# Will this change to a Trainium2 kernel pass its check?

The kernel runs 3 model parts in a row (opt, t5dec, granited) on the 8 cores of one Trainium2 chip. It is written with Tile and Bass and kept as a source tree under src/, which a build step joins into one file. The check builds it, runs it in the instruction-level simulator with the race detector on, and compares the outputs with a reference. The source before the change passes.

## The change

~~~diff
--- a/src/common/residual.py
+++ b/src/common/residual.py
@@ -3,8 +3,8 @@
 from src.common.kit import ALU, BF16, F32, G, J, KT, P, by_feature
 from src.common.project import accumulate
 from src.common.weave import Soon
-SCATTER = {"a": 7.0, "b": 9.0, "c": 10.0}
-GATHER = {"a": 9.0, "b": 13.0, "c": 14.0}
+SCATTER = {"a": 8.0, "b": 11.0, "c": 12.0}
+GATHER = {"a": 10.0, "b": 15.0, "c": 16.0}
 def send_sums(kit, grp, m, w, c=0):
     arena = kit.arena
     rows = kit.boxes.rows(grp, c)
--- a/src/common/stream.py
+++ b/src/common/stream.py
@@ -42,9 +42,6 @@
         for n in names:
             self.open += self.held.pop(n)
             del self.views[n]
-    def extend(self, offsets):
-        self.open += range(len(self.offsets), len(self.offsets) + len(offsets))
-        self.offsets = self.offsets + offsets
     def slot(self):
         k = self.open.pop(0)
         self.held.setdefault(self.name, []).append(k)
--- a/src/granited/layer.py
+++ b/src/granited/layer.py
@@ -3,7 +3,7 @@
 from src.granited import attention, cache, ffn, residual, weights
 from src.granited.config import B, HT, LAYERS
 from src.granited.consts import Consts
-GATHER = 5.5
+GATHER = 6.5
 class Granite:
     def __init__(self, kit, first_gain):
         self.kit, self.c, self.g, self.first_gain = kit, Consts(kit), weights.gains(kit), first_gain
--- a/src/granited/residual.py
+++ b/src/granited/residual.py
@@ -47,7 +47,7 @@
         kit.flip(tp[:B, m * P : (m + 1) * P], own16[:, m * B : (m + 1) * B])
     mine = arena.tile("g_mine", [B, 2 * P], BF16)
     nc.vector.tensor_copy(out=mine[:].rearrange("b (p m) -> b m p", m=2), in_=tp[:B, : 2 * P].rearrange("b (m p) -> b m p", m=2))
-    rows = kit.boxes.rows_tiles[0][:B, :]
+    rows = kit.boxes.full_tiles[1][:B, :]
     kit.exchange.gather(rows, mine[:], "R b f -> S b (R f)")
     nc.sync.dma_start(out=out, in_=rows)
 
--- a/src/layout.py
+++ b/src/layout.py
@@ -21,8 +21,6 @@
         plan[name] = [base + k * size for k in range(slots)]
         base += size * slots
     return base
-def slots(base, end):
-    return [base + 2 * SLOT * k for k in range((end - base) // (2 * SLOT))]
 def plan():
     out = {}
     boxes = stack(out, 0, CONSTS)
@@ -35,7 +33,7 @@
     tail = stack(out, later, t5.RINGS)
     end = stack(out, tail, opt.TAIL)
     assert stack(out, tail, GRANITED) <= end
-    out["w"] = slots(-(-end // 32) * 32, LIMIT)
-    out["w_more"] = slots(early, tail) + slots(source, shared)
+    weights = -(-end // 32) * 32
+    out["w"] = [weights + 2 * SLOT * k for k in range((LIMIT - weights) // (2 * SLOT))]
     return out
 
--- a/src/schedule.py
+++ b/src/schedule.py
@@ -54,7 +54,9 @@
         opt_weights.plan_up(kit, 1)
         opt_weights.plan_down(kit, 1)
         t5_weights.plan_layer(kit)
+        t5_weights.plan_feed(kit, LEAD)
         granite_weights.plan(kit)
+        t5_weights.plan_feed(kit, TAIL)
     def run(self):
         kit, w = self.kit, self.kit.weaver
         kit.stream.window(4, None)
@@ -115,7 +117,6 @@
         for c in (1, 2):
             yield from collect.send(kit, CHUNK, self.late[c - 1], [(0, CHUNK.n, y0[c * P : (c + 1) * P, :], box.rows_tiles[c][:])], after)
         yield lambda: TAIL in self.t5.finished
-        kit.stream.extend(kit.arena.plan["w_more"])
         b16 = collect.rounded(kit, TAIL, self.t5.finished[TAIL], 4)
         yield from collect.send(kit, TAIL, b16, [(0, TAIL.n, y1[LEAD.total :, :], box.out_tile[LEAD.total :, :])])
 
--- a/src/t5dec/ffn.py
+++ b/src/t5dec/ffn.py
@@ -6,10 +6,12 @@
     slots = grp.slots(h)
     hid = arena.tile("t_hid", [P, HT, n], BF16, slot)
     for m in range(HT):
-        yield from kit.stream.need(f"t5gu{m}")
+        name = f"t5gu{m}{grp.name}"
+        yield from kit.stream.need(name)
         acc = arena.acc()
-        for a, w in enumerate(kit.stream.get(f"t5gu{m}")):
+        for a, w in enumerate(kit.stream.get(name)):
             feature_major(kit, grp.tokens(acc[:, a * n : (a + 1) * n]), w, 0, slots)
+        kit.stream.free(name)
         g = arena.tile("t_gate", [P, n], F32)
         nc.scalar.activation(out=g[:], in_=acc[:, :n], func=ACT.Gelu_apprx_tanh)
         nc.vector.tensor_tensor(out=hid[:, m, :], in0=g[:], in1=acc[:, n : 2 * n], op=ALU.mult)
--- a/src/t5dec/layer.py
+++ b/src/t5dec/layer.py
@@ -58,10 +58,9 @@
         self.passed("w_cq", "w_co")
         h = yield from self.normed(grp, "g_m")
         hid = yield from ffn.hidden(kit, grp, h, int(not lead))
-        self.passed(*(f"gu{m}" for m in range(HT)))
-        downs = [f"t5d{m}" for m in range(0, HT, 2)]
+        downs = [f"t5d{m}{grp.name}" for m in range(0, HT, 2)]
         yield from s.need(*downs)
         yield from self.added(grp, [hid[:, m, :] for m in range(HT)], [w for n in downs for w in s.get(n)])
-        self.passed(*(f"d{m}" for m in range(0, HT, 2)))
+        s.free(*downs)
         self.finished[grp] = self.x[grp]
 
--- a/src/t5dec/weights.py
+++ b/src/t5dec/weights.py
@@ -31,8 +31,9 @@
     s.plan("t5w_o", 1, lambda: output(kit, kit.ins["t5dec_w_o"]))
     s.plan("t5w_cq", 1, lambda: square(kit, kit.ins["t5dec_w_cq"]))
     s.plan("t5w_co", 1, lambda: output(kit, kit.ins["t5dec_w_co"]))
+def plan_feed(kit, grp):
     for m in range(HT):
-        s.plan(f"t5gu{m}", 1, lambda m=m: gate_up(kit, m))
+        kit.stream.plan(f"t5gu{m}{grp.name}", 1, lambda m=m: gate_up(kit, m))
     for m in range(0, HT, 2):
-        s.plan(f"t5d{m}", 1, lambda m=m: down(kit, m))
+        kit.stream.plan(f"t5d{m}{grp.name}", 1, lambda m=m: down(kit, m))
 
~~~

## Review

The diff changes the stream's slot list, the T5 feed weights, the SCATTER, GATHER and granite GATHER values and the tile behind the granite gather in src/granited/residual.py. Question: how does src/common/stream.py hand out, hold and free slots, and which waits guard a refill?

~~~text
$ cat -n src/common/stream.py | sed -n '1,80p'
1	from src.common.exchange import AFTER
2	from src.common.kit import BF16, P
3	SLOT = 4096
4	RUN, RUN_LONG = 512, 1024
5	LANES = 3
6	FREELY = 1000
7	SECONDS = 3.6
8	class Stream:
9	    def __init__(self, kit):
10	        self.kit = kit
11	        self.offsets = kit.arena.plan["w"]
12	        self.open, self.held, self.views, self.due = list(range(len(self.offsets))), {}, {}, {}
13	        self.lanes = [kit.tc.alloc_semaphore(f"lane{n}") for n in range(LANES)]
14	        self.loads, self.clock, self.run, self.queue = 0, 0.0, RUN, []
15	        self.budget, self.pending, self.after = FREELY, 0, None
16	    def plan(self, name, slots, load):
17	        self.queue.append((name, slots, load))
18	    def hold(self):
19	        self.budget = 0
20	    def window(self, loads, after):
21	        self.budget, self.after = loads, after
22	    def loader(self):
23	        while self.queue:
24	            name, slots, load = self.queue.pop(0)
25	            self.pending = slots
26	            if slots:
27	                yield lambda: len(self.open) >= slots and self.budget >= slots
28	            self.budget, self.pending = self.budget - slots, 0
29	            self.name = name
30	            self.views[name] = load()
31	            self.due[name] = self.clock
32	            yield
33	    def need(self, *names):
34	        names_left = [n for n, _, _ in self.queue]
35	        last = max((names_left.index(n) + 1 for n in names if n in names_left), default=0)
36	        self.budget = max(self.budget, sum(slots for _, slots, _ in self.queue[:last]) + self.pending)
37	        yield lambda: all(n in self.views for n in names)
38	        yield max(0.0, max(self.due[n] for n in names) - self.kit.weaver.now)
39	    def get(self, name):
40	        return self.views[name]
41	    def free(self, *names):
42	        for n in names:
43	            self.open += self.held.pop(n)
44	            del self.views[n]
45	    def extend(self, offsets):
46	        self.open += range(len(self.offsets), len(self.offsets) + len(offsets))
47	        self.offsets = self.offsets + offsets
48	    def slot(self):
49	        k = self.open.pop(0)
50	        self.held.setdefault(self.name, []).append(k)
51	        return self.kit.arena.place(f"w{k}", self.offsets[k], [P, SLOT], BF16)
52	    def fill(self, tile, moves):
53	        sync = self.kit.nc.sync
54	        lane = self.lanes[self.loads % LANES]
55	        self.loads += 1
56	        self.clock = max(self.clock, self.kit.weaver.now) + SECONDS
57	        with self.kit.tc.tile_critical(name=f"load{self.loads}", done={(lane, 16 * len(moves)): [tile]}) as section:
58	            for out, src in moves:
59	                sync.dma_start(out=out, in_=src).then_inc(lane, 16)
60	        if self.after is not None:
61	            self.kit.tc.add_manual_dep(section, self.after.ins.name, AFTER, reason="loads wait for the exchange")
62	    def flat(self, src):
63	        n, tile = src.shape[1], self.slot()
64	        ways = max(1, min(2, n // self.run))
65	        runs = [t.rearrange("p (r n) -> p r n", n=n if ways == 1 else self.run) for t in (tile[:, :n], src)]
66	        self.fill(tile, [[r[:, a::ways, :] for r in runs] for a in range(ways)])
67	        return tile[:, :n]
68	    def blocks(self, src):
69	        _, a, n = src.shape
70	        tile = self.slot()
71	        view = tile[:, : a * n].rearrange("p (a n) -> p a n", n=n)
72	        self.fill(tile, [[t[:, :, at : min(at + self.run, n)] for t in (view, src)] for at in range(0, n, self.run)])
73	        return view
~~~

Slots are handed out in queue order by loader(), from self.open, and free() returns them; lines 42 to 44 raise a key error on a name not held. Hazards so far: loader head-of-line blocking, slot reuse, the new gather tile, the raised SCATTER and GATHER values. Question: what do the fibers in the second half of schedule.py wait on, and what does the extend call at the old line 118 wait on?

~~~text
$ cat -n src/schedule.py | sed -n '80,150p'
80	        yield
81	        yield from self.t5.mem.task()
82	    def late_constants(self):
83	        yield 60.0
84	        self.granite = Granite(self.kit, self.vectors["granite"][:, 0, :])
85	    def critical(self):
86	        kit, opt = self.kit, self.opt
87	        yield from opt.chain(0)
88	        self.x0 = collect.rounded(kit, CHUNK, opt.result[0], 0)
89	        yield lambda: opt.done[1, "attended"] == 3
90	        t, g = self.t5, self.granite
91	        t.enter(self.x0)
92	        kit.weaver.add(TAIL_GROUP, t.task(TAIL))
93	        yield from t.task(LEAD)
94	        a16 = collect.rounded(kit, LEAD, t.finished[LEAD], 1)
95	        yield lambda: self.late is not None
96	        kit.weaver.add(KEYS, g.keys())
97	        kit.weaver.add(KEYS, self.small_rows(a16))
98	        yield from g.task(a16, kit.outs[2][:, :])
99	    def small_rows(self, a16):
100	        box = self.kit.boxes.out_tile[: LEAD.total, :]
101	        yield from collect.send(self.kit, LEAD, a16, [(0, LEAD.n, self.kit.outs[1][: LEAD.total, :], box)])
102	        yield 6.0
103	        self.granite.own(box)
104	    late = None
105	    def outputs(self):
106	        kit, opt, box = self.kit, self.opt, self.kit.boxes
107	        y0, y1 = kit.outs[0], kit.outs[1]
108	        yield lambda: len(opt.result) == 3
109	        self.late = [collect.rounded(kit, CHUNK, opt.result[c], 1 + c) for c in (1, 2)]
110	        used = kit.exchange.used
111	        yield lambda: kit.exchange.used > used + 2
112	        after = kit.exchange.arrived
113	        spans = [(0, LEAD.n, y0[: LEAD.total, :], box.full_tiles[2][: LEAD.total, :]), (LEAD.n, TAIL.n, y0[LEAD.total : P, :], box.full_tiles[2][LEAD.total :, :])]
114	        yield from collect.send(kit, CHUNK, self.x0, spans, after)
115	        for c in (1, 2):
116	            yield from collect.send(kit, CHUNK, self.late[c - 1], [(0, CHUNK.n, y0[c * P : (c + 1) * P, :], box.rows_tiles[c][:])], after)
117	        yield lambda: TAIL in self.t5.finished
118	        kit.stream.extend(kit.arena.plan["w_more"])
119	        b16 = collect.rounded(kit, TAIL, self.t5.finished[TAIL], 4)
120	        yield from collect.send(kit, TAIL, b16, [(0, TAIL.n, y1[LEAD.total :, :], box.out_tile[LEAD.total :, :])])
~~~

T5 TAIL runs at TAIL_GROUP beside LEAD, then granite follows LEAD; w_more came only after TAIL finished. TAIL feed loads now sit behind all granite loads. Question: how many w slots exist, and what lies where in the plan?

~~~text
$ cat -n src/layout.py | sed -n '1,60p'
1	from src.common.consts import CONSTS
2	from src.common.mailbox import BOXES
3	from src.common.stream import SLOT
4	from src.granited.plan import RINGS as GRANITED
5	from src.opt import plan as opt
6	from src.t5dec import plan as t5
7	LIMIT = 212_700
8	KB = 1024
9	SHARED = [
10	    ("row", 4 * KB, 2),
11	    ("x_out", KB // 2, 5),
12	    ("n_sq", KB, 2),
13	    ("n_t", KB, 2),
14	    ("n_stat", 128, 8),
15	    ("n_part", 128, 4),
16	    ("a_stat", 32, 16),
17	]
18	def stack(plan, base, rings):
19	    for name, size, slots in rings:
20	        assert name not in plan and size % 32 == 0, name
21	        plan[name] = [base + k * size for k in range(slots)]
22	        base += size * slots
23	    return base
24	def slots(base, end):
25	    return [base + 2 * SLOT * k for k in range((end - base) // (2 * SLOT))]
26	def plan():
27	    out = {}
28	    boxes = stack(out, 0, CONSTS)
29	    source = stack(out, boxes, BOXES)
30	    shared = stack(out, source, t5.EARLY)
31	    early = stack(out, shared, SHARED)
32	    later = stack(out, early, opt.RINGS)
33	    assert stack(out, early, t5.ATTENTION) <= later
34	    stack(out, later, [("boot", KB // 2, 8)])
35	    tail = stack(out, later, t5.RINGS)
36	    end = stack(out, tail, opt.TAIL)
37	    assert stack(out, tail, GRANITED) <= end
38	    out["w"] = slots(-(-end // 32) * 32, LIMIT)
39	    out["w_more"] = slots(early, tail) + slots(source, shared)
40	    return out
~~~

Question: how many slots does each granite plan entry take in src/granited/weights.py?

~~~text
$ cat -n src/granited/weights.py | sed -n '1,70p'
1	from src.common.consts import boot, const
2	from src.common.kit import BF16, CORES, F32, G, J, P
3	from src.granited.config import LAYERS
4	from src.common.stream import RUN_LONG
5	from src.opt.weights import square
6	def by_owner(w, m):
7	    return w.rearrange("(r p m) n -> p r (m n)", r=CORES, p=P, m=m)
8	def gains(kit):
9	    nc, out = kit.nc, {}
10	    for name in ("g_a", "g_m"):
11	        n = 3 * CORES
12	        raw = boot(kit, 2 * P, BF16, n)
13	        nc.scalar.dma_start(out=raw[:], in_=kit.ins["granited_" + name].rearrange("l (r f) -> (l r) f", r=CORES))
14	        ps = kit.arena.turn()
15	        cols = raw[:].rearrange("n (p m) -> n m p", m=2)
16	        for m in range(2):
17	            nc.tensor.transpose(ps[:, m * n : (m + 1) * n], cols[:, m, :], kit.ident[:n, :n])
18	        out[name] = const(kit, f"v_gr_{name}", [P, 3, 2 * CORES], F32)
19	        nc.vector.tensor_copy(out=out[name][:].rearrange("p l (r m) -> p m (l r)", m=2), in_=ps[:, : 2 * n].rearrange("p (m n) -> p m n", m=2))
20	    return out
21	def query(kit, l):
22	    w = kit.ins["granited_w_q"][l]
23	    if l == 0:
24	        return square(kit, w)
25	    return kit.stream.blocks(by_owner(w, 2)).rearrange("p r (m n) -> p (r m) n", m=2)
26	def key_value(kit, l):
27	    ws = [kit.ins["granited_w_" + n][l] for n in "kv"]
28	    if l == 0:
29	        return beside(kit.stream, [w.rearrange("(j p g) n -> p j g n", j=J, g=G) for w in ws])
30	    return beside(kit.stream, [w.rearrange("(r p m) n -> p r m n", r=CORES, m=2) for w in ws])
31	def beside(s, sources):
32	    tile, (_, a, m, n) = s.slot(), sources[0].shape
33	    view = tile[:, : a * m * 2 * n].rearrange("p (a m n) -> p a m n", a=a, m=m)
34	    s.fill(tile, [(view[:, :, j, part * n : (part + 1) * n], src[:, :, j, :]) for part, src in enumerate(sources) for j in range(m)])
35	    return view.rearrange("p a m n -> p (a m) n")
36	def past(kit, name, l):
37	    return kit.stream.blocks(kit.ins[f"granited_{name}_past"][l, :, 0].rearrange("b (p s) e -> p b (s e)", s=2))
38	def output(kit, l):
39	    t = kit.stream.blocks(kit.ins["granited_w_o"][l].rearrange("(k p) n -> p k n", p=P))
40	    return [t[:, k, :] for k in range(16)]
41	def half(kit, name, l, m, h):
42	    t = kit.stream.blocks(by_owner(kit.ins["granited_" + name][l], m)[:, 4 * h : 4 * h + 4, :])
43	    n = t.shape[2] // m
44	    return [t[:, a, j * n : (j + 1) * n] for a in range(4) for j in range(m)]
45	def plan(kit):
46	    s = kit.stream
47	    empty = lambda: s.slot()
48	    s.plan("g_run", 0, lambda: setattr(s, "run", RUN_LONG))
49	    s.plan("g_block", 1, empty)
50	    for l in range(LAYERS):
51	        s.plan(f"g{l}k", 1, lambda l=l: past(kit, "k", l))
52	        s.plan(f"g{l}kt", 1, empty)
53	        s.plan(f"g{l}q", 1, lambda l=l: query(kit, l))
54	        s.plan(f"g{l}kv", 1, lambda l=l: key_value(kit, l))
55	        s.plan(f"g{l}v", 1, lambda l=l: past(kit, "v", l))
56	        s.plan(f"g{l}o", 1, lambda l=l: output(kit, l))
57	        for name, m in (("w_gate", 2), ("w_up", 2), ("w_down", 4)):
58	            for h in range(2):
59	                s.plan(f"g{l}{name}{h}", 1, lambda l=l, name=name, m=m, h=h: half(kit, name, l, m, h))
~~~

The T5 layer frees its feed weights through passed() before the change and directly after it. Question: what does passed() count, and which frees stay shared by both groups?

~~~text
$ cat -n src/t5dec/layer.py | sed -n '1,70p'
1	from collections import Counter
2	from src.common import norm, residual
3	from src.common.groups import LEAD, TAIL
4	from src.common.kit import BF16, P
5	from src.t5dec import cross_attention, ffn, self_attention
6	from src.t5dec.config import EPS, HT
7	from src.t5dec.memory import Memory
8	class Layer:
9	    def __init__(self, kit, vectors):
10	        self.kit, self.x, self.done, self.finished = kit, {}, Counter(), {}
11	        self.g = {n: vectors["t5" + n][:, 0, :] for n in ("g_a", "g_c", "g_m")}
12	        self.mem = Memory(kit)
13	    def enter(self, x16):
14	        self.cache = self_attention.Cache(self.kit)
15	        own = x16[:].rearrange("p (k i) -> p k i", i=LEAD.n + TAIL.n)
16	        for grp, part in ((LEAD, own[:, :, : LEAD.n]), (TAIL, own[:, :, LEAD.n :])):
17	            x = self.x[grp] = residual.own(self.kit, grp, 0)
18	            self.kit.nc.vector.tensor_copy(out=grp.grid(x[:]), in_=part)
19	    def normed(self, grp, gain):
20	        h = self.kit.arena.tile(f"h_own_{grp.name}", [P, grp.width], BF16, 0)
21	        yield from norm.rms_norm(self.kit, grp, self.x[grp][:], self.g[gain], EPS, h[:], 3 if grp is TAIL else 0)
22	        return (yield from residual.share(self.kit, grp, h))
23	    def added(self, grp, m, w):
24	        rows = yield from residual.send_sums(self.kit, grp, m, w)
25	        self.x[grp] = residual.fold(self.kit, grp, rows, self.x[grp], self.x[grp])
26	    def passed(self, *names):
27	        for n in names:
28	            self.done[n] += 1
29	            if self.done[n] == 2:
30	                self.kit.stream.free("t5" + n)
31	    def scored(self, attend, q, over):
32	        yield self.kit.scores.free
33	        permit = self.kit.scores.take()
34	        out = yield from attend(self.kit, permit, q, over)
35	        self.kit.scores.give(permit)
36	        return [out[:, a, :] for a in range(2)]
37	    def task(self, grp):
38	        kit, s, lead = self.kit, self.kit.stream, grp is LEAD
39	        h = yield from self.normed(grp, "g_a")
40	        yield from s.need("t5w_q", "t5w_k", "t5w_v")
41	        yield lambda: lead or self.done["projected"]
42	        q = yield from self_attention.project(kit, grp, h, [s.get("t5w_" + n) for n in "qkv"], self.cache)
43	        self.done["projected"] = 1
44	        self.passed("w_q", "w_k", "w_v")
45	        attend = self_attention.lead if lead else self_attention.tail
46	        mix = yield from self.scored(attend, q, self.cache)
47	        yield from s.need("t5w_o")
48	        yield from self.added(grp, mix, s.get("t5w_o"))
49	        self.passed("w_o")
50	        h = yield from self.normed(grp, "g_c")
51	        yield lambda: self.mem.ready
52	        yield from s.need("t5w_cq")
53	        q = yield from cross_attention.queries(kit, grp, h, s.get("t5w_cq"))
54	        attend = cross_attention.lead if lead else cross_attention.tail
55	        mix = yield from self.scored(attend, q, self.mem)
56	        yield from s.need("t5w_co")
57	        yield from self.added(grp, mix, s.get("t5w_co"))
58	        self.passed("w_cq", "w_co")
59	        h = yield from self.normed(grp, "g_m")
60	        hid = yield from ffn.hidden(kit, grp, h, int(not lead))
61	        self.passed(*(f"gu{m}" for m in range(HT)))
62	        downs = [f"t5d{m}" for m in range(0, HT, 2)]
63	        yield from s.need(*downs)
64	        yield from self.added(grp, [hid[:, m, :] for m in range(HT)], [w for n in downs for w in s.get(n)])
65	        self.passed(*(f"d{m}" for m in range(0, HT, 2)))
66	        self.finished[grp] = self.x[grp]
~~~

The granite layer consumes its stream weights after LEAD. Question: in what order does src/granited/layer.py need and free them, and how is its GATHER used?

~~~text
$ cat -n src/granited/layer.py | sed -n '1,80p'
1	from src.common import softmax
2	from src.common.kit import BF16, CORES, P
3	from src.granited import attention, cache, ffn, residual, weights
4	from src.granited.config import B, HT, LAYERS
5	from src.granited.consts import Consts
6	GATHER = 5.5
7	class Granite:
8	    def __init__(self, kit, first_gain):
9	        self.kit, self.c, self.g, self.first_gain = kit, Consts(kit), weights.gains(kit), first_gain
10	        self.turned, self.mine = set(), None
11	    def keys(self):
12	        s = self.kit.stream
13	        for l in range(LAYERS):
14	            yield from s.need(f"g{l}k", f"g{l}kt")
15	            kt = s.get(f"g{l}kt")[:].rearrange("p (b t) -> p b t", b=B)
16	            yield from cache.turn(self.kit, s.get(f"g{l}k"), kt)
17	            s.free(f"g{l}k")
18	            self.turned.add(l)
19	    def enter(self, x16):
20	        yield from self.kit.stream.need("g_block")
21	        self.c.blanks(self.kit.stream.get("g_block"))
22	        full = self.kit.boxes.entry()
23	        yield from self.exchange(full, x16[:], 1.0, 5)
24	        return full.rearrange("p r (k i) -> p k r i", i=4)
25	    def exchange(self, box, mine, behind, loads):
26	        self.kit.stream.hold()
27	        arrived = self.kit.exchange.gather(box, mine)
28	        yield GATHER + behind
29	        self.kit.stream.window(loads, arrived)
30	    def share(self, loads):
31	        full = self.kit.boxes.residual()
32	        yield from self.exchange(full, self.mine[:], 0.7, loads)
33	        return full.rearrange("p r (m b) -> p (r m) b", m=2)
34	    def own(self, rows):
35	        self.mine = residual.own_part(self.kit, rows)
36	    def attend(self, l, full):
37	        kit, c, s = self.kit, self.c, self.kit.stream
38	        gain = self.g["g_a"][:, l, :] if l else self.first_gain
39	        yield from s.need(f"g{l}q", f"g{l}kv")
40	        xg, rstd = residual.normed(kit, c, full, gain)
41	        q, k = yield from attention.project(kit, c, xg, rstd, s.get(f"g{l}q"), s.get(f"g{l}kv"))
42	        s.free(f"g{l}q", f"g{l}kv")
43	        yield lambda: l in self.turned
44	        prob = kit.arena.tile("g_prob", [P, 2, P + B], BF16)
45	        kt = s.get(f"g{l}kt")[:].rearrange("p (b t) -> p b t", b=B)
46	        yield kit.scores.free
47	        permit = kit.scores.take()
48	        softmax.rows(kit, attention.scores(kit, permit, c, q, k, kt), prob[:], "g_stat")
49	        kit.scores.give(permit)
50	        s.free(f"g{l}kt")
51	        yield 1.9
52	        yield from s.need(f"g{l}v")
53	        m = yield from attention.mix(kit, c, prob, s.get(f"g{l}v"))
54	        s.free(f"g{l}v")
55	        mixes = kit.boxes.mixes()
56	        yield from self.exchange(mixes, m[:], 0.0, 1)
57	        return mixes.rearrange("p r (t b) -> p (r t) b", b=B)
58	    def project(self, l, mixes):
59	        s = self.kit.stream
60	        yield from s.need(f"g{l}o")
61	        yield lambda: self.mine is not None
62	        self.mine = residual.add(self.kit, self.mine, s.get(f"g{l}o"), [mixes[:, k, :] for k in range(16)])
63	        s.free(f"g{l}o")
64	        return (yield from self.share(3))
65	    def feed(self, l, full):
66	        kit, s = self.kit, self.kit.stream
67	        names = [f"g{l}w_{n}{h}" for n in ("gate", "up") for h in range(2)]
68	        yield from s.need(*names)
69	        xg, rstd = residual.normed(kit, self.c, full, self.g["g_m"][:, l, :])
70	        parts = [s.get(n) for n in names]
71	        hid = ffn.hidden(kit, xg, rstd, parts[0] + parts[1], parts[2] + parts[3])
72	        s.free(*names)
73	        hids = kit.boxes.hidden()
74	        yield from self.exchange(hids, hid[:].rearrange("p m b -> p (m b)"), 2.0, 1)
75	        return hids.rearrange("p r (m b) -> p (r m) b", b=B)
76	    def down(self, l, hids):
77	        s = self.kit.stream
78	        names = [f"g{l}w_down{h}" for h in range(2)]
79	        yield from s.need(*names)
80	        w = s.get(names[0]) + s.get(names[1])
~~~

The granite output gather moves from rows_tiles[0] to full_tiles[1]. Question: what tiles does src/granited/residual.py gather into, and what does its last store read?

~~~text
$ cat -n src/granited/residual.py | sed -n '1,60p'
1	from concourse import bass
2	from src.common.kit import ACT, ALU, BF16, D, F32, P
3	from src.common.project import accumulate
4	from src.granited.config import B, EPS, RES
5	def own_part(kit, rows):
6	    nc, arena = kit.nc, kit.arena
7	    pid = nc.vector.partition_id()
8	    mine = arena.tile("g_mine", [B, 2 * P], BF16)
9	    nc.vector.tensor_copy(out=mine[:], in_=rows[:, bass.ds(pid * (2 * P), 2 * P)])
10	    tp = arena.turn()
11	    cols = mine[:].rearrange("b (p m) -> b m p", m=2)
12	    for m in range(2):
13	        kit.flip(tp[:, m * B : (m + 1) * B], cols[:, m, :])
14	    own = arena.tile("g_own", [P, 2 * B], F32)
15	    nc.vector.tensor_copy(out=own[:], in_=tp[:, : 2 * B])
16	    return own
17	def normed(kit, c, x, gain):
18	    nc, arena = kit.nc, kit.arena
19	    shape = list(x.shape)
20	    wide = (lambda t: t) if len(shape) == 3 else (lambda t: t.rearrange("p k (r i) -> p k r i", i=4))
21	    scale = gain.unsqueeze(2) if len(shape) == 3 else gain.unsqueeze(2).unsqueeze(3)
22	    xg = arena.tile("g_xg", [P, 16, B], BF16)
23	    nc.vector.tensor_tensor(out=wide(xg[:]), in0=x, in1=scale.to_broadcast(shape), op=ALU.mult)
24	    sq = arena.tile("g_sq", [P, 16, B], BF16)
25	    nc.scalar.activation(out=wide(sq[:]), in_=x, func=ACT.Square)
26	    ps = arena.acc()
27	    accumulate(kit, ps[:, :B], [(c.ones[:], sq[:, k, :]) for k in range(16)])
28	    rstd = arena.tile("g_rstd", [P, B], F32)
29	    nc.scalar.activation(out=rstd[:], in_=ps[:, :B], func=ACT.Ln, scale=1.0 / D, bias=kit.eps[EPS][:])
30	    nc.scalar.activation(out=rstd[:], in_=rstd[:], func=ACT.Exp, scale=-0.5)
31	    return xg, rstd[:]
32	def odd(w, m):
33	    return w.rearrange("p (f m) -> p m f", m=2)[:, m, :]
34	def add(kit, own, w, tokens):
35	    acc = kit.arena.acc()
36	    for m in range(2):
37	        accumulate(kit, acc[:, m * B : (m + 1) * B], [(odd(a, m), t) for a, t in zip(w, tokens)])
38	    new = kit.arena.tile("g_own", [P, 2 * B], F32)
39	    kit.nc.vector.scalar_tensor_tensor(out=new[:], in0=acc[:, : 2 * B], scalar=RES, in1=own[:], op0=ALU.mult, op1=ALU.add)
40	    return new
41	def finish(kit, own, out):
42	    nc, arena = kit.nc, kit.arena
43	    own16 = arena.tile("g_mix", [P, 2 * B], BF16)
44	    nc.vector.tensor_copy(out=own16[:], in_=own[:])
45	    tp = arena.turn()
46	    for m in range(2):
47	        kit.flip(tp[:B, m * P : (m + 1) * P], own16[:, m * B : (m + 1) * B])
48	    mine = arena.tile("g_mine", [B, 2 * P], BF16)
49	    nc.vector.tensor_copy(out=mine[:].rearrange("b (p m) -> b m p", m=2), in_=tp[:B, : 2 * P].rearrange("b (m p) -> b m p", m=2))
50	    rows = kit.boxes.rows_tiles[0][:B, :]
51	    kit.exchange.gather(rows, mine[:], "R b f -> S b (R f)")
52	    nc.sync.dma_start(out=out, in_=rows)
~~~

The new target tile full_tiles[1] belongs to the mailboxes. Question: what shapes do src/common/mailbox.py lines give to full_tiles and rows_tiles, and which boxes functions return them?

~~~text
$ cat -n src/common/mailbox.py | sed -n '1,70p'
1	from src.common.groups import CHUNK, LEAD, TAIL
2	from src.common.kit import BF16, CORES, F32, P
3	BOXES = [("box_rows", 4096, 3), ("box_full", 4096, 3), ("box_a", 2048, 1), ("box_out", 4096, 1)]
4	class Mailboxes:
5	    def __init__(self, kit):
6	        tile = lambda name, n: kit.arena.tile(name, [P, n], BF16)
7	        self.rows_tiles = [tile("box_rows", 2048) for _ in range(3)]
8	        self.full_tiles = [tile("box_full", 2048) for _ in range(3)]
9	        self.a_tile, self.out_tile = tile("box_a", 1024), tile("box_out", 2048)
10	        self.all = [t[:] for t in (*self.rows_tiles, *self.full_tiles, self.a_tile, self.out_tile)]
11	    def rows(self, grp, c=0):
12	        return self.a_tile[:, :512] if grp is LEAD else self.rows_tiles[c][: grp.total, :]
13	    def full(self, grp, c=0):
14	        tile = self.a_tile[:, 512:] if grp is LEAD else self.full_tiles[c][:, : CORES * grp.width]
15	        return tile.rearrange("p (r f) -> p r f", r=CORES)
16	    def entry(self):
17	        return self.full_tiles[1][:, :512].rearrange("p (r f) -> p r f", r=CORES)
18	    def mixes(self):
19	        return self.full_tiles[1][:, 512:1024].rearrange("p (r f) -> p r f", r=CORES)
20	    def residual(self):
21	        return self.full_tiles[1][:, 1024:].bitcast(F32).rearrange("p (r f) -> p r f", r=CORES)
22	    def hidden(self):
23	        return self.a_tile[:].rearrange("p (r f) -> p r f", r=CORES)
~~~

full_tiles[1] carries entry, mixes and residual in three column ranges, while the final gather now covers its first B partitions across all of them. Question: in the last layer, which exchange precedes finish() and is anything still to read residual()?

~~~text
$ cat -n src/granited/layer.py | sed -n '76,120p'
76	    def down(self, l, hids):
77	        s = self.kit.stream
78	        names = [f"g{l}w_down{h}" for h in range(2)]
79	        yield from s.need(*names)
80	        w = s.get(names[0]) + s.get(names[1])
81	        self.mine = residual.add(self.kit, self.mine, w, [hids[:, k, :] for k in range(CORES * HT)])
82	        s.free(*names)
83	        if l < LAYERS - 1:
84	            return (yield from self.share(5))
85	    def task(self, x16, out):
86	        full = yield from self.enter(x16)
87	        for l in range(LAYERS):
88	            mixes = yield from self.attend(l, full)
89	            full = yield from self.project(l, mixes)
90	            hids = yield from self.feed(l, full)
91	            full = yield from self.down(l, hids)
92	        residual.finish(self.kit, self.mine, out)
~~~

down() calls no share in the last layer, so finish() follows the hids exchange, and need() keeps budget at least at pending. The T5 feed now runs for TAIL long after LEAD, beside granite. Question: how large are the T5 rings?

~~~text
$ grep -rnE . src/t5dec/plan.py
1:EARLY = [
2:    ("t_ck", 4096, 1),
3:    ("t_cv", 4096, 1),
4:]
5:ATTENTION = [
6:    ("t_q", 512, 2),
7:    ("t_k", 512, 1),
8:    ("t_vts", 512, 1),
9:    ("t_v", 512, 2),
10:    ("t_s", 2048, 1),
11:    ("t_mix", 512, 2),
12:    ("t_prob", 2048, 2),
13:    ("y_a", 1024, 2),
14:]
15:RINGS = [
16:    ("t_turned", 2048, 2),
17:    ("x_own_a", 256, 1),
18:    ("x_own_b", 768, 1),
19:    ("h_own_a", 128, 1),
20:    ("h_own_b", 384, 1),
21:    ("t_hid", 1280, 2),
22:    ("t_gate", 512, 2),
23:]
~~~

The tail region is laid after T5's rings. Question: what do opt.RINGS and opt.TAIL hold?

~~~text
$ grep -rnE . src/opt/plan.py
1:RINGS = [
2:    ("o_k", 1536, 1),
3:    ("o_v", 1536, 1),
4:    ("o_vt", 512, 3),
5:    ("a_prob", 1536, 4),
6:    ("a_turned", 1536, 4),
7:    ("mix", 512, 3),
8:    ("q", 512, 3),
9:]
10:TAIL = [
11:    ("o_hid", 2048, 2),
12:    ("x_own_c", 1024, 6),
13:    ("h_own", 512, 3),
14:]
~~~

The number of w slots depends on the constants' size. Question: what do CONSTS and the group definitions say?

~~~text
$ grep -rnE 'CONSTS =|\("const|^HT|HT =|LAYERS|LEAD =|TAIL =|CHUNK =|TABLES =|\("v_|CONSTS' src
src/common/kit.py:8:TABLES = "natural_log_exp_and_others"
src/common/groups.py:16:CHUNK = Group("c", 16)
src/common/groups.py:17:LEAD = Group("a", 4)
src/common/groups.py:18:TAIL = Group("b", 12)
src/common/consts.py:4:CONSTS = [("const", 32, 288)]
src/common/consts.py:9:    at = arena.count.get("const", 0)
src/t5dec/config.py:4:HT = 5
src/layout.py:1:from src.common.consts import CONSTS
src/layout.py:28:    boxes = stack(out, 0, CONSTS)
src/opt/chain.py:8:from src.opt.config import CHUNKS, EPS, HT, LAYERS, SCALE
src/opt/chain.py:16:        b = const(kit, "o_bq8", [P, LAYERS, 2], F32)
src/opt/chain.py:38:        for l in range(LAYERS):
src/opt/config.py:1:LAYERS = 2
src/opt/config.py:7:HT = HID // 128
src/opt/plan.py:10:TAIL = [
src/granited/config.py:1:LAYERS = 3
src/granited/config.py:8:HT = 4
src/granited/layer.py:4:from src.granited.config import B, HT, LAYERS
src/granited/layer.py:13:        for l in range(LAYERS):
src/granited/layer.py:83:        if l < LAYERS - 1:
src/granited/layer.py:87:        for l in range(LAYERS):
src/granited/weights.py:3:from src.granited.config import LAYERS
src/granited/weights.py:50:    for l in range(LAYERS):
~~~

Question: does the changed queue order neither stop nor race?

## Verdict

1. The change loads T5 feed weights once per group, TAIL's behind granite's; drops w_more; moves granite's last gather to full_tiles[1]; raises every value of SCATTER and GATHER, and granite's own GATHER.
2. Slots: layout sizes give constants 9216 and an end of 105984, so (212700-105984)/8192 leaves 13. LEAD's feed stands before granite's and is freed by LEAD. Granite waits on nothing that TAIL's feed gives, so its frees open the slots. Refills go through arena.place, so Tile likely orders them after the readers.
3. Budget: hold() can zero what TAIL's need() asked, and need() raises it only once. Windows (5, 1, 3, 1, 5) and pending in each need() refill it. By the last layer 24 granite items and g2k are likely freed, so 38 loads fit: granite's 37 and t5gu0b. A later hold likely still leaves one load for TAIL's next name.
4. Mailbox: TAIL, c=0, still uses rows_tiles[0] late, so the old box would be the risk. full_tiles[1] was last read as residual() by normed() in feed(); hids depends on both reads, and finish() follows the arrival of all hids. mixes and entry were read earlier.
5. The heaviest risk is the budget stall in 3; it likely does not fire.

Forecast: passes.

## The check

~~~text
tile_stack_opt_t5dec_granited.py: 43 modules, 1768 lines
Relative error of output 0 in the simulator: 4.762e-03
Relative error of output 1 in the simulator: 6.260e-03
Relative error of output 2 in the simulator: 7.118e-03
1 passed
~~~

## What the pass rests on

The check passed, with relative errors of 4.762e-03, 6.260e-03 and 7.118e-03, so the changed queue order neither stopped nor raced. Question: does the final gather need full_tiles[1], now that TAIL's feed loads stand behind granite's and TAIL may still use rows_tiles[0] when granite ends?

The buffer choice in finish() keeps granite's last gather out of rows_tiles[0], where TAIL's scatter of its down sums lands and fold() reads. TAIL's feed weights are loaded behind granite's, so that scatter or read likely falls near granite's end. Without the choice, a peer's gather can write the first B partitions of rows_tiles[0] while TAIL's rows arrive or are read, as likely nothing between cores orders the two. The race detector should report it.

~~~diff
--- a/src/granited/residual.py
+++ b/src/granited/residual.py
@@ -47,7 +47,7 @@
         kit.flip(tp[:B, m * P : (m + 1) * P], own16[:, m * B : (m + 1) * B])
     mine = arena.tile("g_mine", [B, 2 * P], BF16)
     nc.vector.tensor_copy(out=mine[:].rearrange("b (p m) -> b m p", m=2), in_=tp[:B, : 2 * P].rearrange("b (m p) -> b m p", m=2))
-    rows = kit.boxes.full_tiles[1][:B, :]
+    rows = kit.boxes.rows_tiles[0][:B, :]
     kit.exchange.gather(rows, mine[:], "R b f -> S b (R f)")
     nc.sync.dma_start(out=out, in_=rows)
 
~~~

Data race: the race detector likely raises RaceCondition on box_rows0, between a peer's final granite gather and TAIL's last scatter or its read in fold(). The build should pass.

~~~text
tile_stack_opt_t5dec_granited.py: 43 modules, 1768 lines
E   concourse.bass_interp.WorkerRaceCondition: Worker process crashed during simulation: 1 (exit code 1), 2 (exit code 1), 3 (exit code 1), 4 (exit code 1), 5 (exit code 1), 6 (exit code 1), 7 (exit code 1), 8 (exit code 1)
E   Worker 1 raised bass_rust.RaceCondition: Multi-core race on box_rows0_100: prior op issued by core 0, current op issued by core 1 (detected on core 0)
E   WRITE(box_rows0_100) without proper synchronization with prior op READ(box_rows0_100) that updates DMAHW3_88 to 64, but this WRITE only waited on DMAHW3_88 >= 48. The prior op is SDMA packets on HWDGE queue of SP (qSPDynamicHW) engines 0,1,2,3,4,5,6,7,8,9,10,11,12,13,14,15 (#241 on engine 0).
E   Prior Instruction I-7098 :  SP DMACopy wait:S[DMAHW3_88]>=48 out=[dt.bfloat16@out_2_set:[[2048, 32], [1, 2048]]] in=[dt.bfloat16@box_rows0_100_set:[[2048, 32], [1, 2048]]] queue=qSPDynamicHW mode=Copy oob_is_err=True cce_op=AluOpType.bypass single_packet=False ant_dge_precooked=True  update:S[DMAHW3_88]+=16 layer=timed_kernel
E   Current Instruction I-7128 :  PL RemoteDMABroadcastHostgenTriggerAnt wait:S[Activation_88]>=268 out=[dt.bfloat16@box_rows0_100_set:[[2048, 96], [1, 2048]]] in=[dt.bfloat16@row1_7099_set:[[2048, 96], [1, 2048]]] contiguous_bytes=4096 remote_sem=154 remote_sem_name=collective_53_88 local_sem_update=SyncUpdate(sync_type='semaphore', id=178, ant_name='DMAHOSTGEN2_88', update_mode='sem-add-imm', update_value=16, update_reg=None) src_stride_d=3145728 src_stride_i=262144 src_stride_j=0 dst_stride_s=3145728 dst_stride_i=262144 dst_stride_j=0 dim_i=12 dim_j=1 dst_shared=False cce=0 cce_dtype=0 replica_group_size=8 port_peer_only=False  layer=timed_kernel
E   Prior READ AP: PhysicalAccessPattern(ap=[[2048, 32], [1, 2048]], offset=0, dtype=dt.bfloat16, dynamic_ap_info=None, memref='box_rows0_100', memsetref='box_rows0_100_set', shape_register=None, bass_ap=None)
E   Current WRITE AP: PhysicalAccessPattern(ap=[[2048, 12], [1, 2048]], offset=24576, dtype=dt.bfloat16, dynamic_ap_info=None, memref='box_rows0_100', memsetref='box_rows0_100_set', shape_register=None, bass_ap=None)
E   Shadow view of prior READ:3072
E   Shadow view of current WRITE:1731
E   Prior Instruction Traceback:
E     File "test_sim_stack_opt_t5dec_granited.py", line 1161, in test_tile_stack_opt_t5dec_granited
E       _rtest()
E     File "test_sim_stack_opt_t5dec_granited.py", line 867, in test_tile_stack_opt_t5dec_granited
E       _ret = tile_stack_opt_t5dec_granited_kernel(tc, ins, outs)
E     File "src/main.py:6, in tile_stack_opt_t5dec_granited_kernel
E       schedule__run(tc, ins, outs)
E     File "src/schedule.py:33, in schedule__run
E       schedule__Program(kit).run()
E     File "src/schedule.py:70, in run
E       w.run()
E     File "src/common/weave.py:25, in run
E       item = next(task.gen)
E     File "src/schedule.py:100, in critical
E       yield from g.task(a16, kit.outs[2][:, :])
E     File "src/granited/layer.py:92, in task
E       granited_residual__finish(self.kit, self.mine, out)
E     File "src/granited/residual.py:52, in granited_residual__finish
E       nc.sync.dma_start(out=out, in_=rows)
E   Current Instruction Traceback:
E     File "test_sim_stack_opt_t5dec_granited.py", line 1161, in test_tile_stack_opt_t5dec_granited
E       _rtest()
E     File "test_sim_stack_opt_t5dec_granited.py", line 867, in test_tile_stack_opt_t5dec_granited
E       _ret = tile_stack_opt_t5dec_granited_kernel(tc, ins, outs)
E     File "src/main.py:6, in tile_stack_opt_t5dec_granited_kernel
E       schedule__run(tc, ins, outs)
E     File "src/schedule.py:33, in schedule__run
E       schedule__Program(kit).run()
E     File "src/schedule.py:70, in run
E       w.run()
E     File "src/common/weave.py:25, in run
...
E       trigger = self.tc.nc.gpsimd.remote_dma_broadcast_einops(
E     File "concourse/bass.py", line 830, in remote_dma_broadcast_einops
E   (The other workers' errors are in this exception's `raised`, and on stderr.)
1 failed
~~~

## Why

finish() gathers into full_tiles[1] and its store on the SP queue reads that tile, while TAIL's sums land in rows_tiles[0]. With only the tile put back to rows_tiles[0], the run raised RaceCondition on box_rows0: core 1's Pool trigger scattered 96 rows, 12 of them into core 0's tile, against finish()'s 32-row output read there. That write had waited on DMAHW3_88 >= 48, and the read raises it to 64. The runs isolate the tile within the changed kernel; they do not isolate queue order, slot count, budget or raised waits. In these runs the output read of the final gather's tile held on rows_tiles[0] before the change, with T5's feed loads queued ahead of granite's, and raced there in the changed version, with TAIL's queued behind them, where full_tiles[1] held.

Read before the verdict: src/common/stream.py:1-80, src/schedule.py:80-150, src/layout.py:1-60, src/granited/weights.py:1-70, src/t5dec/layer.py:1-70, src/granited/layer.py:1-80, src/granited/residual.py:1-60, src/common/mailbox.py:1-70, src/granited/layer.py:76-120.
